# Will this change to a Trainium2 kernel pass its check?

The kernel runs 3 model parts in a row (gte, moonl, ernie) on the 8 cores of one Trainium2 chip. It is written with Tile and Bass and kept as a source tree under src/, which a build step joins into one file. The check builds it, runs it in the instruction-level simulator with the race detector on, and compares the outputs with a reference. The source before the change passes.

## The change

~~~diff
--- a/src/gte/qkv.py
+++ b/src/gte/qkv.py
@@ -73,20 +73,19 @@
     dve.wait_ge(s.rp, 12)
     for j, (out, cols) in enumerate(((slice(0, 320), slice(0, 320)), (slice(320, 384), slice(256, 320)), (slice(384, 640), slice(0, 256)))):
         dve.tensor_scalar(g.qm[:, out], g.q[:, 0, cols], k.c.pick[:, min(j, 1) : min(j, 1) + 1], None, op0=ALU.mult).then_inc(s.rp, 1)
-def pool(k):
-    pool, g, s = k.nc.gpsimd, k.g, k.s
-    for dst, src, name in ((g.wkh, g.wk, "wk"), (g.wqh, g.wq, "wq")):
-        rows = dst[:].rearrange("p t b (x h d) -> p t b x h d", x=2, h=2)
-        cols = src[:].rearrange("p t (h x d) -> p t h x d", h=3, x=2)
-        landed(k, pool, name)
-        for x in range(2):
-            pool.tensor_copy(rows[:, :, 0, x], cols[:, :, 0:2, x]).then_inc(s.wh, 1)
-            pool.tensor_copy(rows[:, :, 1, x, 0], cols[:, :, 2, x]).then_inc(s.wh, 1)
-    pool.memset(g.v[:, :, :, 64:65], 1.0).then_inc(s.ones, 1)
-def pool_zeros(k):
+def pool(k, dst, src, name):
+    pool, s = k.nc.gpsimd, k.s
+    rows = dst[:].rearrange("p t b (x h d) -> p t b x h d", x=2, h=2)
+    cols = src[:].rearrange("p t (h x d) -> p t h x d", h=3, x=2)
+    landed(k, pool, name)
+    for x in range(2):
+        pool.tensor_copy(rows[:, :, 0, x], cols[:, :, 0:2, x]).then_inc(s.wh, 1)
+        pool.tensor_copy(rows[:, :, 1, x, 0], cols[:, :, 2, x]).then_inc(s.wh, 1)
+def pool_fill(k):
     g = k.g
     for w in (g.wkh, g.wqh):
         k.nc.gpsimd.memset(w[:].rearrange("p t b (x h d) -> p t b x h d", x=2, h=2)[:, :, 1, :, 1], 0.0)
     k.nc.gpsimd.memset(g.diag[:, 7, :], 0.0)
     k.nc.gpsimd.memset(g.pT[:, :, :, 320:384], 1.0)
+    k.nc.gpsimd.memset(g.v[:, :, :, 64:65], 1.0).then_inc(k.s.ones, 1)
 
--- a/src/schedule.py
+++ b/src/schedule.py
@@ -54,9 +54,10 @@
 def pool(k):
     nc, s = k.nc, k.s
     consts.pool(k)
-    g_qkv.pool_zeros(k)
+    g_qkv.pool_fill(k)
+    g_qkv.pool(k, k.g.wkh, k.g.wk, "wk")
     g_turn.pool(k)
-    g_qkv.pool(k)
+    g_qkv.pool(k, k.g.wqh, k.g.wq, "wq")
     exchange.hello(k)
     consts.pool_loads(k)
     attention.pool(k, k.ga)
~~~

## Review

The change moves the wkh copies on gpsimd ahead of g_turn.pool, leaves the wqh copies after it, and moves the ones increment before both. This read asks what order src/schedule.py gives sync and gpsimd.

~~~text
$ cat -n src/schedule.py | sed -n '1,80p'
1	from types import SimpleNamespace
2	from src.common import arena, attention, consts, params, sems, stream
3	from src.common import exchange, warm
4	from src.common.exchange import FIRST_GOT, SENT
5	from src.ernie import attn as e_attn
6	from src.ernie import keys as e_keys
7	from src.ernie import loads as e_loads
8	from src.ernie import mlp as e_mlp
9	from src.ernie import oproj as e_oproj
10	from src.ernie import plan as e_plan
11	from src.ernie import qkv as e_qkv
12	from src.gte import attn as g_attn
13	from src.gte import loads as g_loads
14	from src.gte import mlp as g_mlp
15	from src.gte import oproj as g_oproj
16	from src.gte import plan as g_plan
17	from src.gte import qkv as g_qkv
18	from src.gte import rows as g_rows
19	from src.gte import turn as g_turn
20	from src.moonl import attn as m_attn
21	from src.moonl import inp as m_inp
22	from src.moonl import lift as m_lift
23	from src.moonl import loads as m_loads
24	from src.moonl import mlp as m_mlp
25	from src.moonl import oproj as m_oproj
26	from src.moonl import plan as m_plan
27	from src.moonl import proj as m_proj
28	from src.moonl import reorder as m_reorder
29	from src.moonl import rows as m_rows
30	def loads(k):
31	    s, gate = k.s, stream.gate
32	    values = e_loads.values(k)
33	    items = g_loads.own(k) + g_loads.up_w(k) + g_loads.down_w(k) + m_loads.queries(k)
34	    items += [gate(s.s_mix, 2 * SENT)] + m_loads.latent(k)
35	    items += [gate(s.s_x1, 3 * SENT)] + m_loads.out_w(k) + m_loads.gate_up_w(k)
36	    items += [gate(s.s_part, 3 * SENT), gate(s.dn, 4)] + e_loads.keys(k)
37	    items += [gate(s.s_lat, 4 * SENT)] + m_loads.down_w(k) + e_loads.small(k) + e_loads.gate_w(k)
38	    items += [gate(s.s_mmix, SENT)] + values
39	    items += [gate(s.s_h2, 3 * SENT)] + e_loads.queries(k)
40	    items += [gate(s.s_mpart, 3 * SENT), gate(s.s_y, SENT)] + e_loads.out_w(k) + e_loads.up_w(k)
41	    return items
42	def sp(k):
43	    nc, s = k.nc, k.s
44	    first = g_loads.inputs(k) + g_loads.out_w(k) + g_loads.gate_w(k)
45	    stream.issue(k, first, window=sems.RING)
46	    k.pid = nc.sync.partition_id()
47	    rest = loads(k)
48	    k.at = stream.places(first + rest)
49	    stream.issue(k, rest, len(first))
50	    for arrived, n, done in ((s.l0, 2, s.done0), (s.l1, 4, s.done1)):
51	        nc.sync.wait_ge(s.rw, n)
52	        nc.sync.wait_ge(arrived, FIRST_GOT)
53	        nc.sync.nop().then_inc(done, 1)
54	def pool(k):
55	    nc, s = k.nc, k.s
56	    consts.pool(k)
57	    g_qkv.pool_zeros(k)
58	    g_turn.pool(k)
59	    g_qkv.pool(k)
60	    exchange.hello(k)
61	    consts.pool_loads(k)
62	    attention.pool(k, k.ga)
63	    g_attn.pool(k)
64	    g_oproj.pool(k)
65	    m_reorder.pool(k)
66	    g_mlp.pool(k)
67	    m_inp.pool(k)
68	    m_proj.pool(k)
69	    m_lift.pool(k)
70	    g_rows.pool(k)
71	    attention.pool(k, k.ma)
72	    e_mlp.clear(k)
73	    m_attn.pool(k)
74	    m_oproj.pool(k)
75	    m_mlp.pool(k)
76	    m_rows.pool(k)
77	    e_oproj.pool(k)
78	    e_mlp.pool(k)
79	    for sem, sends in ((s.s_mpart, 3), (s.s_y, 1), (s.sent, 7)):
80	        nc.gpsimd.wait_ge(sem, sends * SENT)
~~~

The diff shows that wh and ones are the semaphores incremented by the moved instructions. This read asks who waits on them and on rp in src/gte/qkv.py, and with which counts.

~~~text
$ cat -n src/gte/qkv.py | sed -n '1,80p'
1	from concourse import bass
2	from src.common.isa import ACT, ALU, spread
3	from src.common.stream import landed
4	BANKS = ((4, 5), (6, 7), (0, 1))
5	VBANKS = ((2, (0, 1)), (3, (2, 3)), (4, (4,)))
6	def block_bank(k, b, part):
7	    return k.bank.f32(BANKS[b][part], 320)
8	def v_bank(k, i):
9	    bank, tiles = VBANKS[i]
10	    return k.bank.f32(bank, 192 * len(tiles)).rearrange("p (t n) -> p t n", n=192)
11	def pe(k, b):
12	    pe, g, s = k.nc.tensor, k.g, k.s
13	    mine = k.pid_pe % 2
14	    if b == 0:
15	        pe.wait_ge(s.xt_d, 2)
16	        pe.wait_ge(s.xt_a, 1)
17	        pe.wait_ge(s.wh, 4)
18	        pe.wait_ge(s.par, 1)
19	    elif b == 1:
20	        pe.wait_ge(s.xt_a, 2)
21	        pe.wait_ge(s.xt_d, 3)
22	    else:
23	        pe.wait_ge(s.wh, 8)
24	    cols = bass.ds(mine * 320, 320) if b == 2 else slice(320 * b, 320 * b + 320)
25	    w = g.wqh if b == 2 else g.wkh
26	    for part in range(2):
27	        for t in range(6):
28	            last = pe.matmul(block_bank(k, b, part), w[:, t, part, :], g.xT[:, t, cols], start=t == 0, stop=t == 5)
29	        last.then_inc(s.qk, 1)
30	def pe_values(k):
31	    pe, g, s = k.nc.tensor, k.g, k.s
32	    landed(k, pe, "wv")
33	    landed(k, pe, "bv")
34	    pe.wait_ge(s.tab, 2)
35	    for i, (_, tiles) in enumerate(VBANKS):
36	        if i == 2:
37	            pe.wait_ge(s.raw, 1)
38	        for j, tile in enumerate(tiles):
39	            pe.matmul(v_bank(k, i)[:, j], k.c.ones[0:1, :], g.bv[:], start=True, stop=False)
40	            for t in range(6):
41	                last = pe.matmul(v_bank(k, i)[:, j], g.xT[:, t, tile * 128 : tile * 128 + 128], g.wv[:, t, :], start=False, stop=t == 5)
42	        last.then_inc(s.vp, 1)
43	def act(k):
44	    act, g, s = k.nc.scalar, k.g, k.s
45	    act.wait_ge(s.par, 1)
46	    for b in range(3):
47	        for part in range(2):
48	            act.wait_ge(s.qk, 2 * b + part + 1)
49	            j = 2 * part + (b < 2)
50	            act.activation(g.raw[:, b, part, :], block_bank(k, b, part), ACT.Identity, bias=k.c.qkb[:, j : j + 1]).then_inc(s.raw, 1)
51	    act.wait_ge(s.ones, 2)
52	    for i, (_, tiles) in enumerate(VBANKS):
53	        act.wait_ge(s.vp, i + 1)
54	        act.copy(g.v[:, tiles[0] : tiles[-1] + 1, :, 0:64], v_bank(k, i).rearrange("p t (h d) -> p t h d", h=3)).then_inc(s.vv, 1)
55	def rotate(k, b, out, cols):
56	    dve, g, s = k.nc.vector, k.g, k.s
57	    both = lambda ap: spread(ap, 1, 2)
58	    dve.wait_ge(s.rp, 4 * b)
59	    dve.wait_ge(s.raw, 2 * b + 2)
60	    x = g.raw[:, b]
61	    dve.tensor_tensor(g.t[:, 1][0:64], x[64:128], both(g.sinT[64:128, cols]), op=ALU.mult).then_inc(s.rp, 1)
62	    dve.tensor_tensor(g.t[:, 1][64:128], x[0:64], both(g.sinT[0:64, cols]), op=ALU.mult).then_inc(s.rp, 1)
63	    dve.tensor_tensor(g.t[:, 0], x, both(g.cosT[:, cols]), op=ALU.mult).then_inc(s.rp, 1)
64	    dve.wait_ge(s.rp, 4 * b + 3)
65	    dve.tensor_tensor(out, g.t[:, 0], g.t[:, 1], op=ALU.add).then_inc(s.rp, 1)
66	def dve(k):
67	    dve, g, s = k.nc.vector, k.g, k.s
68	    dve.wait_ge(s.tab, 2)
69	    for b in range(2):
70	        cols = slice(320 * b, 320 * b + 320)
71	        rotate(k, b, g.kk[:, :, cols], cols)
72	    rotate(k, 2, g.q[:], bass.ds(k.pid_dve % 2 * 320, 320))
73	    dve.wait_ge(s.rp, 12)
74	    for j, (out, cols) in enumerate(((slice(0, 320), slice(0, 320)), (slice(320, 384), slice(256, 320)), (slice(384, 640), slice(0, 256)))):
75	        dve.tensor_scalar(g.qm[:, out], g.q[:, 0, cols], k.c.pick[:, min(j, 1) : min(j, 1) + 1], None, op0=ALU.mult).then_inc(s.rp, 1)
76	def pool(k):
77	    pool, g, s = k.nc.gpsimd, k.g, k.s
78	    for dst, src, name in ((g.wkh, g.wk, "wk"), (g.wqh, g.wq, "wq")):
79	        rows = dst[:].rearrange("p t b (x h d) -> p t b x h d", x=2, h=2)
80	        cols = src[:].rearrange("p t (h x d) -> p t h x d", h=3, x=2)
~~~

The diff names the semaphores wh and ones and the helper landed. This search asks for their uses in src/.

~~~text
$ grep -rnE '\bs\.(wh|ones)\b|\bwh\b|"ones"|\bones\b|landed\(' src
src/gte/turn.py:20:        landed(k, pe, f"x{ORDER[n]}")
src/gte/turn.py:43:    landed(k, pe, "xo")
src/gte/turn.py:82:    landed(k, nc.gpsimd, "cos")
src/gte/turn.py:84:    landed(k, nc.gpsimd, "sin")
src/gte/mlp.py:12:        landed(k, pe, name)
src/gte/attn.py:27:        return nc.tensor.matmul(st, k.c.ones[:], diag[:, 320 * h : 320 * h + 320], start=False, stop=True)
src/gte/attn.py:41:    k.nc.tensor.wait_ge(k.s.ones, 2)
src/gte/qkv.py:17:        pe.wait_ge(s.wh, 4)
src/gte/qkv.py:23:        pe.wait_ge(s.wh, 8)
src/gte/qkv.py:32:    landed(k, pe, "wv")
src/gte/qkv.py:33:    landed(k, pe, "bv")
src/gte/qkv.py:39:            pe.matmul(v_bank(k, i)[:, j], k.c.ones[0:1, :], g.bv[:], start=True, stop=False)
src/gte/qkv.py:51:    act.wait_ge(s.ones, 2)
src/gte/qkv.py:81:        landed(k, pool, name)
src/gte/qkv.py:83:            pool.tensor_copy(rows[:, :, 0, x], cols[:, :, 0:2, x]).then_inc(s.wh, 1)
src/gte/qkv.py:84:            pool.tensor_copy(rows[:, :, 1, x, 0], cols[:, :, 2, x]).then_inc(s.wh, 1)
src/gte/qkv.py:85:    pool.memset(g.v[:, :, :, 64:65], 1.0).then_inc(s.ones, 1)
src/gte/oproj.py:11:    landed(k, pe, "gwo")
src/ernie/mlp.py:9:        landed(k, pe, name)
src/ernie/mlp.py:41:    k.nc.gpsimd.memset(k.e.x2A[:, 1:8, :], 0.0).then_inc(k.s.ones, 1)
src/ernie/mlp.py:42:    k.nc.gpsimd.memset(k.e.parts[:, 1:8, :], 0.0).then_inc(k.s.ones, 1)
src/ernie/mlp.py:43:    k.nc.gpsimd.wait_ge(k.s.ones, 7)
src/ernie/attn.py:26:        pe.matmul(bank(k, part), k.c.ones[:COLS, :], spread(e.dg[:], 1, n), start=False, stop=True, skip_group_check=True).then_inc(s.emp, 1)
src/ernie/attn.py:27:    pe.matmul(new, k.c.ones[:COLS, :], e.dg[:], start=False, stop=True, skip_group_check=True).then_inc(s.emp, 1)
src/ernie/attn.py:28:    landed(k, pe, "vc")
src/ernie/attn.py:31:        last = pe.matmul(k.bank.f32(0, COLS), k.c.ones[:], e.pT[:, t, :], start=t == 0, stop=t == NK - 1)
src/ernie/qkv.py:17:        last = pe.matmul(k.bank.f32(0, 6).rearrange("p (s n) -> p s n", s=2), k.c.ones[:], e.esq[:, :, t, :], start=t == 0, stop=t == 7)
src/ernie/qkv.py:20:        landed(k, pe, name)
src/ernie/oproj.py:11:    landed(k, pe, "ewo")
src/ernie/oproj.py:19:        last = pe.matmul(k.bank.f32(3, 3), k.c.ones[:], e.esq2[:, t, :], start=t == 0, stop=t == 7)
src/ernie/keys.py:7:    landed(k, pe, "kc")
src/moonl/proj.py:9:    landed(k, pe, "mwkv")
src/moonl/mlp.py:9:        landed(k, pe, name)
src/moonl/attn.py:21:        return nc.tensor.matmul(st, k.c.ones[:], diag, start=False, stop=True)
src/moonl/attn.py:42:    pe.wait_ge(s.ones, 5)
src/moonl/reorder.py:4:    landed(k, pool, "mwq")
src/moonl/lift.py:9:    landed(k, pe, "mlift")
src/moonl/lift.py:41:    pool.memset(m.mv[:, :, :, 64:65], 1.0).then_inc(s.ones, 1)
src/moonl/lift.py:42:    pool.wait_ge(s.ones, 3)
src/moonl/lift.py:44:        pool.memset(t[96:128], 0.0).then_inc(s.ones, 1)
(57 lines in all)
~~~

The last results show pe waits wh 4 and 8 and act waits ones 2. Open hazards: bytes shared by v with an early tile, the count on ones, gpsimd blocked on wk ahead of g_turn.pool, and lost ordering from waits in g_turn.pool. This read asks where the tiles lie.

~~~text
$ cat -n src/gte/plan.py | sed -n '1,60p'
1	from src.common.arena import ACTS, ACTS_END, KB, LAND, W0, W1, W2, W3, stack
2	from src.common.isa import BF, F32, P
3	KEEP = stack(LAND, LAND + 16 * KB, ("land0", (80, 8, 768), BF), ("recv", (40, 8, 192), BF))
4	MLP = stack(W0, W1, ("wg", (P, 6, 768), BF), ("wu", (P, 6, 768), BF), ("wd", (P, 6, 768), BF))
5	WO = stack(W1, W2, ("woA", (P, 4, 768), BF), ("woB", (P, 2, 768), BF))
6	IN = stack(
7	    W2, W3,
8	    ("x", (P, 5, 768), BF), ("cs", (P, 2, 5, 32), BF), ("cs4", (P, 5, 2, 128), BF), ("wq", (P, 6, 192), BF), ("wk", (P, 6, 192), BF), ("wv", (P, 6, 192), BF),
9	    ("wqh", (P, 6, 2, 128), BF), ("wkh", (P, 6, 2, 128), BF), ("bv", (1, 192), BF), ("xT", (P, 6, 640), BF),
10	)
11	ATT = stack(
12	    ACTS, ACTS_END,
13	    ("mix", (P, 3, 192), BF), ("cosT", (P, 640), BF), ("sinT", (P, 640), BF), ("raw", (P, 3, 2, 320), BF), ("q", (P, 2, 320), BF), ("qm", (P, 640), BF), ("kk", (P, 2, 640), BF), ("t", (P, 2, 2, 320), BF),
14	    ("v", (P, 5, 3, 65), BF), ("pT", (P, 2, 5, 384), BF), ("diag", (P, 8, 128), BF), ("mx", (P, 8), F32), ("rc", (P, 2, 3), F32),
15	)
16	OWN = stack(ACTS_END - 3 * KB, ACTS_END, ("xo", (80, 768), BF), ("xoT", (P, 6, 80), BF))
17	ACT = stack(
18	    ACTS + 1920, ACTS_END - 3 * KB,
19	    ("y0T", (P, 6, 80), BF), ("rows", (80, 768), BF), ("zb", (P, 6, 80), BF), ("z", (P, 6, 80), F32), ("c", (P, 6, 80), F32), ("xg", (P, 6, 80), F32), ("sq", (P, 6, 80), BF),
20	    ("rs", (P, 80), F32), ("x1", (P, 6, 80), F32), ("x1T", (P, 4, 6, 80), BF), ("act", (P, 2, 320), F32), ("hid", (P, 6, 320), BF), ("part", (P, 3, 480), BF),
21	    ("psum", (P, 3, 480), BF), ("u", (P, 480), F32), ("mT", (P, 6, 80), BF),
22	)
23	PLAN = {**KEEP, **MLP, **WO, **IN, **ATT, **OWN, **ACT}
~~~

The diff shows that the name wk is now awaited by gpsimd before g_turn.pool. This read asks how landed and issue count loads, and what window the ring imposes.

~~~text
$ cat -n src/common/stream.py | sed -n '1,80p'
1	from src.common.sems import RING
2	WINDOW = 4
3	def load(name, dst, src):
4	    return (name, dst, src)
5	def gate(sem, count):
6	    return (None, sem, count)
7	def places(items):
8	    at = {}
9	    for i, (name, _, _) in enumerate(x for x in items if x[0]):
10	        at.setdefault(name, []).append(i)
11	    return at
12	def issue(k, items, i=0, window=WINDOW):
13	    sp, ring = k.nc.sync, k.s.ring
14	    for name, a, b in items:
15	        if name is None:
16	            sp.wait_ge(a, b)
17	            continue
18	        for j in (i - RING, i - window):
19	            if j >= 0 and (j == i - window or window < RING):
20	                sp.wait_ge(ring[j % RING], 16 * (j // RING + 1))
21	        sp.dma_start(a, b).then_inc(ring[i % RING], 16)
22	        i += 1
23	def landed(k, engine, name):
24	    for i in k.at[name][-RING:]:
25	        engine.wait_ge(k.s.ring[i % RING], 16 * (i // RING + 1))
26	def pieces(name, dst, src, tiles):
27	    n = dst.shape[1]
28	    return [load(name, dst[:, t : min(t + tiles, n)], src[:, t : min(t + tiles, n)]) for t in range(0, n, tiles)]
29	def by_row(k, name):
30	    return k.ins[name][:, :].rearrange("(t p) n -> p t n", p=128)
~~~

The order in src/schedule.py line 44 places g_loads.inputs first. This read asks where wk, wq and the tables stand in that list.

~~~text
$ cat -n src/gte/loads.py | sed -n '1,70p'
1	from concourse import bass
2	from src.common.stream import by_row, load, pieces
3	ORDER = (1, 2, 3, 4, 0)
4	def inputs(k):
5	    g, ins = k.g, k.ins
6	    x = ins["gte_x"][:, :].rearrange("(k p) d -> p k d", p=128)
7	    x = [load(f"x{tile}", g.x[:, tile, :], x[:, tile, :]) for tile in ORDER]
8	    cs = [load(n, g.cs[:, j], ins[f"gte_{n}"][:, :].rearrange("(k p) d -> p k d", p=128)) for j, n in enumerate(("cos", "sin"))]
9	    w = [load(f"w{n}", getattr(g, f"w{n}")[:], ins[f"gte_w_{n}"][:, :].rearrange("(p t) n -> p t n", p=128)) for n in "kqv"]
10	    return x[:2] + w[:1] + x[2:3] + cs + x[3:] + w[1:] + [load("bv", g.bv[:], ins["gte_b_v"][:].unsqueeze(0))]
11	def own(k):
12	    g, x = k.g, k.ins["gte_x"][:, :].rearrange("(j r) d -> r j d", r=8)[bass.ds(k.pid, 1)]
13	    return [load("xo", g.xo[0:64, :], x[:, 16:80, :].squeeze(0)), load("xo", g.xo[64:80, :], x[:, 0:16, :].squeeze(0))]
14	def out_w(k):
15	    g, wo = k.g, k.ins["gte_w_o"][:, :].rearrange("(g x) d -> x g d", x=192)
16	    out = pieces("gwo", g.woA[:], wo[0:128], 2)
17	    out += [load("gwo", g.woB[64 * x : 64 * x + 64], wo[128:192, x::2]) for x in range(2)]
18	    return out
19	def gate_w(k):
20	    return pieces("gwg", k.g.wg[:], by_row(k, "gte_w_gate"), 3)
21	def up_w(k):
22	    return pieces("gwu", k.g.wu[:], by_row(k, "gte_w_up"), 3)
23	def down_w(k):
24	    return pieces("gwd", k.g.wd[:], by_row(k, "gte_w_down"), 2)
~~~

The schedule imports arena, sems and plan modules, so placement is explicit. This search asks for the lines of src/common/arena.py that place tiles.

~~~text
$ grep -rnE . src/common/arena.py
1:from types import SimpleNamespace
2:from src.common.isa import BF, F32, P
3:KB = 1024
4:CONST, CONST_END = 16 * KB, 21 * KB
5:LAND, LAND_END = 21 * KB, 58 * KB
6:ACTS, ACTS_END = 58 * KB, 97 * KB
7:W0, W1, W2, W3, END = 97 * KB, 125 * KB, 137 * KB, 171 * KB, 223 * KB + 512
8:BANK = 512
9:def place(nc, plan):
10:    return SimpleNamespace(**{n: nc.alloc_sbuf_tensor_at(n, list(shape), dtype, offset=off) for n, (off, shape, dtype) in plan.items()})
11:def stack(start, end, *items):
12:    plan, at = {}, start
13:    for name, shape, dtype in items:
14:        size = 4 if dtype == F32 else 2
15:        for n in shape[1:]:
16:            size *= n
17:        plan[name] = (at, shape, dtype)
18:        at += (size + 31) // 32 * 32
19:    assert at <= end, (items[0][0], at, end)
20:    return plan
21:class Banks:
22:    def __init__(self, nc):
23:        self.all = nc.alloc_psum_tensor("banks", [P, 8 * BANK], F32)
24:    def f32(self, bank, cols, rows=(0, P), at=0):
25:        return self.all[rows[0]:rows[1], bank * BANK + at : bank * BANK + at + cols]
26:    def bf(self, bank, cols, rows=(0, P), at=0):
27:        return self.all[rows[0]:rows[1], bank * BANK + at // 2 : bank * BANK + (at + cols) // 2].bitcast(BF)
~~~

The first read ended at line 80 of src/schedule.py. This read asks for the order of the other engines.

~~~text
$ cat -n src/schedule.py | sed -n '79,158p'
79	    for sem, sends in ((s.s_mpart, 3), (s.s_y, 1), (s.sent, 7)):
80	        nc.gpsimd.wait_ge(sem, sends * SENT)
81	def pe(k):
82	    k.pid_pe = k.nc.tensor.partition_id()
83	    k.nc.tensor.wait_ge(k.s.ones, 1)
84	    warm.keep(k, 6, 7)
85	    g_turn.pe(k, (0, 1, 2))
86	    g_turn.pe_biases(k)
87	    g_qkv.pe(k, 0)
88	    g_turn.pe(k, (3, 4))
89	    g_turn.pe_tables(k)
90	    g_qkv.pe(k, 1)
91	    g_qkv.pe(k, 2)
92	    g_qkv.pe_values(k)
93	    g_attn.pe(k, k.ga)
94	    g_turn.pe_own(k)
95	    params.pe(k)
96	    g_oproj.pe(k)
97	    g_mlp.pe(k)
98	    m_inp.pe(k)
99	    m_proj.pe(k)
100	    g_rows.pe(k)
101	    e_keys.pe(k)
102	    m_lift.pe(k)
103	    m_attn.pe(k, k.ma)
104	    m_oproj.pe(k)
105	    m_mlp.pe(k)
106	    e_qkv.pe(k)
107	    e_attn.pe(k)
108	    m_rows.pe(k)
109	    e_oproj.pe(k)
110	    e_mlp.pe(k)
111	    e_mlp.finish_pe(k)
112	def act(k):
113	    consts.act_loads(k)
114	    k.nc.scalar.preload_act_table_set("natural_log_exp_and_others")
115	    g_turn.act(k)
116	    g_qkv.act(k)
117	    attention.act(k, k.ga)
118	    g_turn.act_own(k)
119	    g_oproj.act(k)
120	    g_mlp.act(k)
121	    m_inp.act(k)
122	    m_proj.act(k)
123	    e_keys.act(k)
124	    m_lift.act(k)
125	    attention.act(k, k.ma)
126	    m_oproj.act(k)
127	    m_mlp.act(k)
128	    e_qkv.act(k)
129	    e_attn.act(k)
130	    e_oproj.act(k)
131	    e_mlp.act(k)
132	    e_mlp.finish_act(k)
133	def dve(k):
134	    k.pid_dve = k.nc.vector.partition_id()
135	    g_turn.dve(k)
136	    g_qkv.dve(k)
137	    attention.dve(k, k.ga)
138	    params.dve(k)
139	    g_oproj.dve(k)
140	    g_mlp.dve(k)
141	    m_inp.dve(k)
142	    m_proj.dve(k)
143	    g_rows.dve(k)
144	    e_keys.dve(k)
145	    m_lift.dve(k)
146	    attention.dve(k, k.ma)
147	    m_oproj.dve(k)
148	    m_mlp.dve(k)
149	    e_qkv.dve(k)
150	    e_attn.dve(k)
151	    m_rows.dve(k)
152	    e_oproj.dve(k)
153	    e_mlp.dve(k)
154	    e_mlp.finish_dve(k)
155	def run(tc, ins, outs):
156	    nc = tc.nc
157	    k = SimpleNamespace(tc=tc, nc=nc, ins=ins, outs=outs, s=sems.make(tc), bank=arena.Banks(nc), tables=consts.tables(nc))
158	    k.c, k.g, k.m, k.e = (arena.place(nc, p) for p in (consts.PLAN, g_plan.PLAN, m_plan.PLAN, e_plan.PLAN))
~~~

The pool engine later enters attention.pool. This read asks on which semaphores the attention engines wait before they touch diag, pT and v.

~~~text
$ cat -n src/common/attention.py | sed -n '1,80p'
1	from src.common.isa import ACT, ALU, AX, cast
2	def pe(k, a):
3	    pe, s = k.nc.tensor, k.s
4	    def score(n):
5	        if n >= a.slots:
6	            pe.wait_ge(s.rd, a.m0 + n - a.slots + 1)
7	        a.scores(n).then_inc(s.sm, 1)
8	    def mix(n):
9	        h, i = divmod(n, a.t)
10	        if i == 0 and h >= 2:
11	            pe.wait_ge(s.nm, a.h0 + h - 1)
12	        last = a.values(h, i)
13	        if i == a.t - 1:
14	            last.then_inc(s.pv, 1)
15	    for n in a.tiles[0]:
16	        score(n)
17	    last = len(a.tiles) * a.t - 1
18	    for n in range(last + 1):
19	        h, i = divmod(n, a.t)
20	        ahead = a.tiles[h + 1] if h + 1 < len(a.tiles) else ()
21	        if n >= 2:
22	            pe.wait_ge(s.p, a.t0 + n - 1)
23	        if i == 0:
24	            pe.wait_ge(s.dg, a.m0 + a.tiles[h][-1] + 1)
25	        a.scores_t(h, i).then_inc(s.st, 1)
26	        if n >= 2:
27	            mix(n - 2)
28	        if i < len(ahead):
29	            score(ahead[i])
30	    for n in (last - 1, last):
31	        pe.wait_ge(s.p, a.t0 + n + 1)
32	        mix(n)
33	def pool(k, a):
34	    pool, s = k.nc.gpsimd, k.s
35	    for n in range(a.tiles[-1][-1] + 1):
36	        rows = a.bank_m(n).shape[0]
37	        if rows < 128:
38	            pool.wait_ge(s.dg, a.m0 + n)
39	        pool.wait_ge(s.rd, a.m0 + n + 1)
40	        pool.tensor_scalar(a.diag[:rows, n, :rows], k.c.id[:rows, :rows], a.mx[:rows, n : n + 1], -1.0, op0=ALU.mult, op1=ALU.mult).then_inc(s.dg, 1)
41	def act(k, a):
42	    act, s = k.nc.scalar, k.s
43	    for h in range(len(a.tiles)):
44	        if h >= 2:
45	            act.wait_ge(s.pv, a.h0 + h - 1)
46	        for i in range(a.t):
47	            act.wait_ge(s.st, a.t0 + a.t * h + i + 1)
48	            for out, cols in a.weights(h, i):
49	                last = act.activation(out, a.bank_t(h, i)[:, cols], ACT.Exp, scale=a.scale)
50	            last.then_inc(s.p, 1)
51	def dve(k, a):
52	    dve, s = k.nc.vector, k.s
53	    def maxima(n):
54	        ps = a.bank_m(n)
55	        rows = ps.shape[0]
56	        dve.wait_ge(s.sm, a.m0 + n + 1)
57	        dve.tensor_reduce(a.mx[:rows, n : n + 1], ps, axis=AX.X, op=ALU.max).then_inc(s.rd, 1)
58	    def normal(h):
59	        out, mixed, sums, recip = a.normal(h)
60	        dve.wait_ge(s.pv, a.h0 + h + 1)
61	        dve.reciprocal(recip, sums).then_inc(s.ls, 1)
62	        dve.wait_ge(s.ls, a.h0 + h + 1)
63	        dve.tensor_tensor(out, mixed, cast(recip, mixed.shape[-1]), op=ALU.mult).then_inc(s.nm, 1)
64	    for h, tiles in enumerate(a.tiles):
65	        for n in tiles:
66	            maxima(n)
67	        if h >= 2:
68	            normal(h - 2)
69	    for h in range(max(0, len(a.tiles) - 2), len(a.tiles)):
70	        normal(h)
~~~

Line 41 of src/gte/attn.py waits ones 2 on tensor. This read asks whether that wait stands ahead of each read of diag, pT and the ones column of v.

~~~text
$ cat -n src/gte/attn.py | sed -n '1,75p'
1	from types import SimpleNamespace
2	from src.common import attention, exchange
3	from src.common.exchange import GOT
4	from src.gte.config import SCALE, TILES
5	def weights(g, h, i):
6	    out = g.pT[:, h % 2, i]
7	    return [(out[:, 256:320], slice(0, 64)), (out[:, 0:256], slice(64, 320))] if h == 1 else [(out[:, 0:320], slice(0, 320))]
8	def describe(k):
9	    nc, g = k.nc, k.g
10	    diag = g.diag[:].rearrange("p n q -> p (n q)")
11	    def queries(h):
12	        return g.q[:, 1, :] if h == 2 else g.qm[:, 320 * h : 320 * h + 320]
13	    def keys(h):
14	        return g.kk[:, h // 2]
15	    def bank_m(n):
16	        return k.bank.f32(2 * (n % 2), 640, rows=(0, 64 if n == 7 else 128))
17	    def bank_t(h, i):
18	        return k.bank.f32(4 + (5 * h + i) % 2, 320)
19	    def scores(n):
20	        q = g.qm[:, 128 * n : 128 * n + 128] if n < 5 else g.q[:, 1, 128 * (n - 5) : min(320, 128 * (n - 4))]
21	        for cols in (slice(0, 512), slice(512, 640)):
22	            last = nc.tensor.matmul(bank_m(n)[:, cols], q, keys(n // 5 * 2)[:, cols], start=True, stop=True)
23	        return last
24	    def scores_t(h, i):
25	        st = bank_t(h, i)
26	        nc.tensor.matmul(st, keys(h)[:, 128 * i : 128 * i + 128], queries(h), start=True, stop=False)
27	        return nc.tensor.matmul(st, k.c.ones[:], diag[:, 320 * h : 320 * h + 320], start=False, stop=True)
28	    def bank_v(h):
29	        return k.bank.f32(6 + h % 2, 195).rearrange("p (x d) -> p x d", d=65)
30	    def values(h, i):
31	        for x in range(3):
32	            last = nc.tensor.matmul(bank_v(h)[:, x], g.pT[:, h % 2, i, 128 * x : 128 * x + 128], g.v[:, i, h, :], start=i == 0 and x == 0, stop=i == 4 and x == 2)
33	        return last
34	    def normal(h):
35	        return g.mix[:, :, 64 * h : 64 * h + 64], bank_v(h)[:, :, 0:64], bank_v(h)[:, :, 64], g.rc[:, h % 2, :]
36	    return SimpleNamespace(tiles=TILES, t=5, slots=2, m0=0, t0=0, h0=0, scores=scores, scores_t=scores_t, values=values, bank_m=bank_m, bank_t=bank_t,
37	                           weights=lambda h, i: weights(g, h, i), scale=SCALE, mx=g.mx, diag=g.diag, normal=normal)
38	def pe(k, a):
39	    k.nc.tensor.wait_ge(k.s.rp, 15)
40	    k.nc.tensor.wait_ge(k.s.vv, 3)
41	    k.nc.tensor.wait_ge(k.s.ones, 2)
42	    attention.pe(k, a)
43	def pool(k):
44	    k.nc.gpsimd.wait_ge(k.s.hi, GOT)
45	    k.nc.gpsimd.wait_ge(k.s.nm, 3)
46	    for part, x in ((0, 3), (1, 2)):
47	        exchange.to_all(k, k.g.recv[24 * part : 24 + 16 * part], k.g.mix[64 * part : 64 * part + 64, 0:x], k.s.xa, k.s.s_mix, "rearrange",
48	                        "R (S j) x n -> S (x j) R n", j=8)
~~~

The pool list in src/schedule.py keeps exchange.hello after the wqh copies. This search asks for uses of cs4, hi, ones and boot in src, in case a peer or engine relied on the old order.

~~~text
$ grep -rnE 'cs4|s\.hi\b|hello|boot|\.cs\b|s\.ones' src
src/gte/turn.py:18:    pe.wait_ge(s.boot, 17)
src/gte/turn.py:36:    pe.wait_ge(s.cs4, 3)
src/gte/turn.py:39:            last = pe.transpose(table_bank(k, j)[:, 128 * tile : 128 * tile + 128], g.cs4[:, tile, j, :], k.c.id[:])
src/gte/turn.py:60:    nc.vector.wait_ge(s.boot, 16)
src/gte/turn.py:61:    nc.vector.tensor_copy(c.id[:], c.id_f[:]).then_inc(s.boot, 1)
src/gte/turn.py:81:    rows = lambda j: g.cs4[:, :, j].rearrange("p t (h d) -> p t h d", h=4)
src/gte/turn.py:83:    nc.gpsimd.tensor_copy(rows(0), spread(g.cs[:, 0], 2, 4)).then_inc(s.cs4, 1)
src/gte/turn.py:85:    nc.gpsimd.tensor_copy(rows(1)[:, :, 0:2], spread(g.cs[:, 1], 2, 2)).then_inc(s.cs4, 1)
src/gte/turn.py:86:    nc.gpsimd.tensor_scalar(rows(1)[:, :, 2:4], spread(g.cs[:, 1], 2, 2), -1.0, None, op0=ALU.mult).then_inc(s.cs4, 1)
src/gte/attn.py:41:    k.nc.tensor.wait_ge(k.s.ones, 2)
src/gte/attn.py:44:    k.nc.gpsimd.wait_ge(k.s.hi, GOT)
src/gte/plan.py:8:    ("x", (P, 5, 768), BF), ("cs", (P, 2, 5, 32), BF), ("cs4", (P, 5, 2, 128), BF), ("wq", (P, 6, 192), BF), ("wk", (P, 6, 192), BF), ("wv", (P, 6, 192), BF),
src/gte/loads.py:8:    cs = [load(n, g.cs[:, j], ins[f"gte_{n}"][:, :].rearrange("(k p) d -> p k d", p=128)) for j, n in enumerate(("cos", "sin"))]
src/gte/qkv.py:51:    act.wait_ge(s.ones, 2)
src/gte/qkv.py:85:    pool.memset(g.v[:, :, :, 64:65], 1.0).then_inc(s.ones, 1)
src/ernie/mlp.py:41:    k.nc.gpsimd.memset(k.e.x2A[:, 1:8, :], 0.0).then_inc(k.s.ones, 1)
src/ernie/mlp.py:42:    k.nc.gpsimd.memset(k.e.parts[:, 1:8, :], 0.0).then_inc(k.s.ones, 1)
src/ernie/mlp.py:43:    k.nc.gpsimd.wait_ge(k.s.ones, 7)
src/moonl/attn.py:42:    pe.wait_ge(s.ones, 5)
src/moonl/lift.py:41:    pool.memset(m.mv[:, :, :, 64:65], 1.0).then_inc(s.ones, 1)
src/moonl/lift.py:42:    pool.wait_ge(s.ones, 3)
src/moonl/lift.py:44:        pool.memset(t[96:128], 0.0).then_inc(s.ones, 1)
src/moonl/lift.py:45:    pool.wait_ge(s.ones, 5)
src/schedule.py:60:    exchange.hello(k)
src/schedule.py:83:    k.nc.tensor.wait_ge(k.s.ones, 1)
src/common/consts.py:12:    ("b_rows", (2, 256), BF), ("qkb", (P, 4), F32), ("pick", (P, 2), F32), ("par_rows", (NROWS, P), BF), ("par", (P, NROWS), F32), ("ecs_rows", (1, 128), BF), ("ecs_rep", (1, 2, 64, 2), BF), ("ecs", (P, 2), F32), ("eps", (P, 2), F32), ("zero", (P, 16), BF), ("hello", (16, 8, 16), BF),
src/common/consts.py:29:    nc.scalar.dma_start(c.id_f[:], k.tables["id_f"][:, :]).then_inc(s.boot, 16)
src/common/consts.py:30:    nc.scalar.wait_ge(s.ones, 1)
src/common/consts.py:50:    nc.gpsimd.memset(c.ones[:], 1.0).then_inc(s.ones, 1)
src/common/exchange.py:9:def hello(k):
src/common/exchange.py:10:    k.nc.gpsimd.wait_ge(k.s.ones, 2)
src/common/exchange.py:11:    to_all(k, k.c.hello[:], k.c.zero[0:16, 0:16], k.s.hi, k.s.sent, "repeat", "R p f -> S p R f")
src/common/sems.py:4:    "boot", "prm", "par_in", "par", "cs4", "wh", "xp", "xt_d", "xt_a", "csp", "tab", "own", "ones", "pcp", "pcd",
~~~

In the new order the wkh copies follow the wkh zeros with the memsets of wqh, diag, pT and v between them. This read asks for the exact strides of the old copies and fills, to compare their bytes.

~~~text
$ cat -n src/gte/qkv.py | sed -n '76,92p'
76	def pool(k):
77	    pool, g, s = k.nc.gpsimd, k.g, k.s
78	    for dst, src, name in ((g.wkh, g.wk, "wk"), (g.wqh, g.wq, "wq")):
79	        rows = dst[:].rearrange("p t b (x h d) -> p t b x h d", x=2, h=2)
80	        cols = src[:].rearrange("p t (h x d) -> p t h x d", h=3, x=2)
81	        landed(k, pool, name)
82	        for x in range(2):
83	            pool.tensor_copy(rows[:, :, 0, x], cols[:, :, 0:2, x]).then_inc(s.wh, 1)
84	            pool.tensor_copy(rows[:, :, 1, x, 0], cols[:, :, 2, x]).then_inc(s.wh, 1)
85	    pool.memset(g.v[:, :, :, 64:65], 1.0).then_inc(s.ones, 1)
86	def pool_zeros(k):
87	    g = k.g
88	    for w in (g.wkh, g.wqh):
89	        k.nc.gpsimd.memset(w[:].rearrange("p t b (x h d) -> p t b x h d", x=2, h=2)[:, :, 1, :, 1], 0.0)
90	    k.nc.gpsimd.memset(g.diag[:, 7, :], 0.0)
91	    k.nc.gpsimd.memset(g.pT[:, :, :, 320:384], 1.0)
~~~

The reads showed that wkh fills and copies use disjoint bytes, and that hello sends c.zero into c.hello. The mix sends after attention go to recv in LAND, outside IN and ATT. The open question for the check is whether the detector accepts each cover named in the verdict.

## Verdict

1. The change puts the ones column of v (ones 2) and the wkh copies (wh 4) before g_turn.pool; the wqh copies stay behind it.
2. Blocking: wk is item 2 of the first sync list, cos and sin items 4 and 5. These loads meet no gate, so gpsimd's wait on wk cannot depend on itself. tensor waits wh 4, then cs4 3, then wh 8, matching the new order.
3. Counts: wk copies still give wh 1 to 4, wq copies 5 to 8. ones is 1 from consts.pool and 2 from the v memset; ones 3 comes in moonl/lift.py, far later on gpsimd.
4. Fills: pT, diag 7 and zeros still precede the ones 2 increment, for which act and tensor wait. diag 7 is rewritten after dg 7. Zeros are half h=1 of block 1, copies use h=0 there and block 0: disjoint.
5. Memory: OWN starts at 36864 from ACTS, beyond the 17184 where v ends.
6. Weighs most: hello waits ones 2, which formerly covered the cs4 and wqh instructions. Now tensor's waits cs4 3 and wh 8 cover them, and gpsimd's nm 3 wait before the mix sends follows attention, which follows both.
7. No hazard should fire; the kernel should pass.

Forecast: passes.

## The check

~~~text
tile_stack_gte_moonl_ernie.py: 43 modules, 1716 lines
Relative error of output 0 in the simulator: 3.685e-03
Relative error of output 1 in the simulator: 6.470e-03
Relative error of output 2 in the simulator: 8.131e-03
1 passed
~~~

## What the pass rests on

The check printed 1 passed, with relative errors 3.685e-03, 6.470e-03 and 8.131e-03 for the three outputs, so no hazard fired. The question now is whether wh 4 protects the read of wkh just because the wk copies come first on gpsimd.

The wait wh 4 in src/gte/qkv.py line 17 counts increments and names no tile. It guards the tensor engine's block 0 read of wkh as long as gpsimd runs the wk copies before the wq copies, the order that the split into two calls now leaves to src/schedule.py. The patch exchanges the two calls and changes nothing else. The wqh copies then bring wh to 4, and tensor reads wkh while its copies stand behind g_turn.pool on gpsimd, with nothing to order the two.

~~~diff
--- a/src/schedule.py
+++ b/src/schedule.py
@@ -55,9 +55,9 @@
     nc, s = k.nc, k.s
     consts.pool(k)
     g_qkv.pool_fill(k)
+    g_qkv.pool(k, k.g.wqh, k.g.wq, "wq")
+    g_turn.pool(k)
     g_qkv.pool(k, k.g.wkh, k.g.wk, "wk")
-    g_turn.pool(k)
-    g_qkv.pool(k, k.g.wqh, k.g.wq, "wq")
     exchange.hello(k)
     consts.pool_loads(k)
     attention.pool(k, k.ga)
~~~

The build should succeed and the simulator should stop with a bad read: a tensor matmul of block 0 likely reads uninitialized bytes of wkh. A RaceCondition on wkh is the less likely form.

~~~text
tile_stack_gte_moonl_ernie.py: 43 modules, 1716 lines
E   concourse.bass_interp.WorkerFailure: Worker process crashed during simulation: 1 (exit code 1), 2 (exit code 1), 3 (exit code 1), 4 (exit code 1), 5 (exit code 1), 6 (exit code 1), 7 (exit code 1), 8 (exit code 1)
E   Worker 1 raised RuntimeError: Attempt to read data for sbuf tensor timed_kernel/wkh_125 (id: 37) accessed memory that's uninitialized [len(self.mem_ids) = 165]
E   caused by RuntimeError: in instruction I-6051: OpDebugInfo(OpDebugInfoData { op_name: None, tensorizer_id: None, filename: Some("tile_stack_gte_moonl_ernie.py"), lineno: Some(981), bass_funcname: Some("gte_qkv__pe"), kernel_name: Some("test_tile_stack_gte_moonl_ernie:timed_kernel"), 
E   (The other workers' errors are in this exception's `raised`, and on stderr.)
1 failed
~~~

## Why

In src/gte/qkv.py the tensor engine waits for wh 4 before block 0 reads wkh, and for wh 8 before block 2 reads wqh. The semaphore wh counts increments and names no tile. In src/schedule.py the changed gpsimd order still runs the four wkh copies before the four wqh copies, so both counts keep their meaning, and that kernel passed. With the two g_qkv.pool calls exchanged, the run failed: gte_qkv__pe read uninitialized bytes of wkh. These runs do not isolate the ones increment, which now precedes the wkh and wqh copies while exchange.hello still waits for ones 2 after them; the pass covers it together with the rest. To carry away: wh 4 served block 0 where the wkh copies came first on gpsimd, and failed it where the wqh copies did.

Read before the verdict: src/schedule.py:1-80, src/gte/qkv.py:1-80, src/gte/plan.py:1-60, src/common/stream.py:1-80, src/gte/loads.py:1-70, src/schedule.py:79-158, src/common/attention.py:1-80, src/gte/attn.py:1-75, src/gte/qkv.py:76-92.
